# Will this change to a Trainium2 kernel pass its check?

The kernel runs 3 model parts in a row (amd135, samvit, qwen05) on the 8 cores of one Trainium2 chip. It is written with Tile and Bass and kept as a source tree under src/, which a build step joins into one file. The check builds it, runs it in the instruction-level simulator with the race detector on, and compares the outputs with a reference. The source before the change passes.

## The change

~~~diff
--- a/src/amd135/attend.py
+++ b/src/amd135/attend.py
@@ -1,6 +1,6 @@
 from src.common import attention, stream
 from src.common.attention import Chunk, KeyTile, QueryTile
-from src.amd135.config import ORDER
+from src.amd135.config import ACT_STEPS, DVE_STEPS, PE_STEPS
 def chunks(k):
     sb = k.sb
     q, key, v, ident = sb.queries, sb.keys, sb.vals, sb.ident
@@ -32,8 +32,7 @@
     done = attention.finished(k, todo, [k.sb.mask_half])
     with k.tc.tile_critical(name=f"amd{layer}_attend", done=done):
         stream.refill(k, loads, done)
-        attention.pe(k, todo, ORDER)
-        attention.act(k, todo)
-        attention.dve(k, todo)
-        attention.pool(k, todo)
+        attention.pe(k, todo, PE_STEPS)
+        attention.act(k, todo, ACT_STEPS)
+        attention.dve(k, todo, DVE_STEPS)
 
--- a/src/amd135/config.py
+++ b/src/amd135/config.py
@@ -3,8 +3,9 @@
 EPS = 1e-6
 GAIN_A = (0, 6)
 GAIN_M = (12, 18)
-ORDER = [step for steps in (
-    "s0 s1 s2 s3 s4 r0 s5 k0 k1 m0 k2 m1 k3 m2 s6 m3 s7 r1 k4 k5 s8 m4 k6 m5 k7 m6 s9 k8 m7 k9 m8 s10 k10 m9 k11 m10 s11 m11 "
-    "r2 k12 k13 m12 k14 m13 k15 m14 k16 m15 k17 m16 k18 m17 k19 m18 m19",
-) for step in ((w[0], int(w[1:])) for w in steps.split())]
+def steps(text):
+    return [(w[0], int(w[1:])) for w in text.split()]
+PE_STEPS = steps("s0 s1 s2 s3 s4 r0 s5 s6 k0 k1 s7 m0 k2 m1 s8 k3 m2 m3 r1 s9 s10 k4 k5 m4 k6 s11 m5 k7 m6 k8 m7 k9 m8 r2 k10 m9 k11 m10 k12 m11 k13 m12 k14 m13 k15 m14 k16 m15 k17 m16 k18 m17 k19 m18 m19")
+ACT_STEPS = steps("c0 x0 x1 x2 x3 c1 x4 x5 x6 x7 x8 c2 x9 x10 x11 x12 x13 x14 x15 x16 x17 x18 x19")
+DVE_STEPS = steps("t0 t1 t2 t3 t4 t5 t6 t7 t8 n0 t9 t10 t11 n1 n2")
 
--- a/src/amd135/feed.py
+++ b/src/amd135/feed.py
@@ -1,4 +1,4 @@
-from src.common import mlp, norm, outproj, stream
+from src.common import attention, mlp, norm, outproj, stream
 from src.common.mlp import DOWN, EXPAND
 from src.amd135.config import EPS, GAIN_M, PIECES, WIDTH
 def pe(k, w, loads):
@@ -61,7 +61,7 @@
         (s.mix_flipped, 2): [sb.mixF[:], sb.mixH[:]],
         (s.mix_ready, 2): [],
         (s.joined, 2): [sb.mixT[:], w["o"][:]],
-        (s.summed, 2): [],
+        (s.summed, 2): [], (s.cleared, 1): [sb.kq[:]],
         (s.squared, 1): [], (s.scaled, 1): [sb.minus_half[:]], (s.pool_step, 3): [],
         (s.flipped, 2): [sb.xn[:]],
         (s.operand, 2): [sb.gains[:]],
@@ -78,6 +78,7 @@
         pe(k, w, loads)
         act(k, st)
         norm.scale(k, st, WIDTH, EPS, True)
+        attention.clear_rows(k)
         dve(k, st, gain, last)
         stream.refill(k, loads, done)
 
--- a/src/common/arena.py
+++ b/src/common/arena.py
@@ -12,11 +12,9 @@
     "turn_a": ([128, 2, 384], BF),
     "turn_b": ([128, 2, 384], BF),
     "turned": ([128, 4, 384], BF),
-    "send_k": ([64, 8, 2, 128], BF),
-    "send_q": ([64, 8, 192], BF),
+    "send_kq": ([64, 8, 448], BF),
     "send_v": ([128, 8, 130], BF),
-    "keys": ([128, 8, 2, 128], BF),
-    "queries": ([128, 8, 192], BF),
+    "kq": ([128, 8, 448], BF),
     "vals": ([128, 8, 130], BF),
     "probs": ([128, 8, 512], BF),
     "inverse": ([128, 12], F32),
@@ -72,6 +70,8 @@
     assert at <= total, (at, total)
     for i, name in enumerate(("ident", "flip", "mask_q", "mask_k")):
         setattr(put, name, put.tables[:, i, :])
+    put.keys = put.kq[:, :, 0:256].rearrange("p r (s f) -> p r s f", s=2)
+    put.queries = put.kq[:, :, 256:448]
     twos = [nc.alloc_psum_tensor(f"banks{i}{i + 1}", [128, 1024], F32) for i in (0, 2)]
     ones = [nc.alloc_psum_tensor(f"bank{i}", [128, 512], F32) for i in range(4, 8)]
     banks = [t[:, c : c + 512] for t in twos for c in (0, 512)] + [t[:] for t in ones]
--- a/src/common/attention.py
+++ b/src/common/attention.py
@@ -4,6 +4,7 @@
 KeyTile = namedtuple("KeyTile", "lhsT rhs lo hi added values")
 Chunk = namedtuple("Chunk", "queries keys outs")
 PAIRS, KEY_BANKS, MIX_BANKS = ((0, 1), (2, 3)), (4, 5), (6, 7)
+ROW_BANKS = (7, 3, 3)
 PROBS = 8
 def width(ap):
     return ap.size() // ap.shape[0]
@@ -13,6 +14,8 @@
     nc, s = k.nc, k.s
     if i >= 2:
         nc.tensor.wait_ge(s.maxed, i - 1)
+    if i == 11:
+        nc.tensor.wait_ge(s.row_copied, 2)
     for n, rhs in tile.scores:
         bank = k.banks[PAIRS[i % 2][n]]
         more = [a for a in tile.added if a[0] == n]
@@ -26,20 +29,20 @@
     nc.vector.wait_ge(s.scored, i + 1)
     scores = k.whole[PAIRS[i % 2][0]][:, 0 : columns(tile)]
     nc.vector.tensor_reduce(sb.negmax[:, i : i + 1], scores, FREE, OP.max, negate=True).then_inc(s.maxed, 1)
-def maxima_to_rows(k, c, j):
+def maxima_to_rows(k, c):
     nc, sb, s = k.nc, k.sb, k.s
-    if j >= 2:
-        nc.tensor.wait_ge(s.raised, j - 1)
+    if c == 2:
+        nc.tensor.wait_ge(s.row_copied, 2)
+    nc.tensor.wait_ge(s.maxed, 4 * c + 4)
     for n in range(4):
         i = 4 * c + n
-        nc.tensor.wait_ge(s.maxed, i + 1)
-        last = nc.tensor.matmul(k.banks[KEY_BANKS[j % 2]][64:65, 128 * n : 128 * n + 128], lhsT=sb.negmax[:, i : i + 1], rhs=sb.ident, start=True, stop=True)
+        last = nc.tensor.matmul(k.banks[ROW_BANKS[c]][64:65, 128 * n : 128 * n + 128], lhsT=sb.negmax[:, i : i + 1], rhs=sb.ident, start=True, stop=True)
     last.then_inc(s.rowed, 1)
-def copy_rows(k, chunk, c, j):
+def copy_rows(k, chunk, c):
     nc, s = k.nc, k.s
     nc.scalar.wait_ge(s.rowed, c + 1)
     rows = chunk.queries[0].rows
-    src = k.banks[KEY_BANKS[j % 2]][64:65, :]
+    src = k.banks[ROW_BANKS[c]][64:65, :]
     nc.scalar.copy(rows, src.rearrange("o (r f) -> o r f", r=rows.shape[1])).then_inc(s.row_copied, 1)
 def spread(k, t, j, c):
     nc, s = k.nc, k.s
@@ -80,44 +83,43 @@
     for lo, hi, out in chunk.outs:
         last = nc.vector.tensor_tensor(out, sums[lo:hi, :, 0:64], inverse[lo:hi].unsqueeze(2).to_broadcast([hi - lo, 4, 64]), OP.mult)
     last.then_inc(s.normed, 1)
+def placed(chunks):
+    out = []
+    for c, chunk in enumerate(chunks):
+        out += [(chunk, c, len(out))] * len(chunk.keys)
+    return out
 def pe(k, chunks, order):
-    first, of = [], []
-    for c, chunk in enumerate(chunks):
-        first.append(len(of))
-        of += [c] * len(chunk.keys)
+    of = placed(chunks)
     for step, i in order:
         if step == "s":
             score(k, chunks[i // 4].queries[i % 4], i)
         elif step == "r":
-            maxima_to_rows(k, i, first[i])
+            maxima_to_rows(k, i)
         else:
-            c = of[i]
-            t = chunks[c].keys[i - first[c]]
+            chunk, c, first = of[i]
             if step == "k":
-                spread(k, t, i, c)
+                spread(k, chunk.keys[i - first], i, c)
             else:
-                mix(k, t, i, c, first[c])
-def act(k, chunks):
-    j = 0
-    for c, chunk in enumerate(chunks):
-        copy_rows(k, chunk, c, j)
-        for t in chunk.keys:
-            raise_up(k, t, j)
-            j += 1
-def dve(k, chunks):
-    tiles = 0
-    for i in range(4):
-        find_max(k, chunks[0].queries[i], i)
-    for c, chunk in enumerate(chunks):
-        if c < 2:
-            for i in range(4):
-                find_max(k, chunks[c + 1].queries[i], 4 * (c + 1) + i)
-        tiles += len(chunk.keys)
-        normalize(k, chunk, c, tiles)
-def pool(k, chunks):
-    nc, sb, s = k.nc, k.sb, k.s
-    nc.gpsimd.wait_ge(s.spread, sum(len(c.keys) for c in chunks))
-    nc.gpsimd.memset(sb.queries[64:65], 0.0).then_inc(s.cleared, 1)
+                mix(k, chunk.keys[i - first], i, c, first)
+def act(k, chunks, order):
+    of = placed(chunks)
+    for step, i in order:
+        if step == "c":
+            copy_rows(k, chunks[i], i)
+        else:
+            raise_up(k, of[i][0].keys[i - of[i][2]], i)
+def dve(k, chunks, order):
+    ends = [len(chunks[0].keys)]
+    for chunk in chunks[1:]:
+        ends.append(ends[-1] + len(chunk.keys))
+    for step, i in order:
+        if step == "t":
+            find_max(k, chunks[i // 4].queries[i % 4], i)
+        else:
+            normalize(k, chunks[i], i, ends[i])
+def clear_rows(k):
+    k.nc.gpsimd.wait_ge(k.s.scaled, 1)
+    k.nc.gpsimd.memset(k.sb.queries[64:65], 0.0).then_inc(k.s.cleared, 1)
 def finished(k, chunks, constants):
     s, sb, bank = k.s, k.sb, k.whole
     n = sum(len(c.keys) for c in chunks)
@@ -126,18 +128,16 @@
         (s.maxed, 12): [bank[0], bank[2]],
         (s.rowed, 3): [sb.negmax[:]],
         (s.row_copied, 3): [],
-        (s.spread, n): [sb.keys[:], sb.tables[:], *(t[:] for t in constants)],
+        (s.spread, n): [sb.kq[:], sb.tables[:], *(t[:] for t in constants)],
         (s.raised, n): [bank[4], bank[5]],
         (s.mixed, n): [sb.vals[:], sb.probs[:]],
         (s.inverted, 3): [],
         (s.normed, 2): [sb.mix_full[:]],
         (s.normed, 3): [sb.mix_half[:], sb.inverse[:], bank[6], bank[7]],
-        (s.cleared, 1): [sb.queries[:]],
     }
 def prepare(k):
     nc, sb = k.nc, k.sb
-    nc.vector.memset(sb.keys[64:128], 0.0)
-    nc.vector.memset(sb.keys[64:65], 1.0)
-    nc.gpsimd.memset(sb.queries[64:128], 0.0)
+    nc.vector.memset(sb.kq[64:128], 0.0)
+    nc.vector.memset(sb.kq[64:65, :, 0:256], 1.0)
     nc.vector.memset(sb.send_v[:, :, 64:130:65], 1.0)
 
--- a/src/common/exchange.py
+++ b/src/common/exchange.py
@@ -1,25 +1,23 @@
 from src.common.kinds import CORES
 GROUP = [list(range(CORES))]
-SLOTS = 5
+SLOTS = 4
 def open_exchange(k, shared, sems):
     return k.tc.collective(replica_groups=GROUP, shared_outs=[t[:] for t in shared], sems=sems)
 def open_attention(k, more=()):
     sb = k.sb
-    return open_exchange(k, [sb.keys, sb.queries, sb.vals, sb.mixF, sb.mixH, *more], SLOTS + len(more))
+    return open_exchange(k, [sb.kq, sb.vals, sb.mixF, sb.mixH, *more], SLOTS + len(more))
 def send(cc, slot, out, src, pattern, acquire, repeat=False):
     how = {"repeat": pattern} if repeat else {"rearrange": pattern}
     inc = cc.remote_dma_broadcast_einops(out, src, remote_sem=cc.sems[slot], **how)
     cc.wait_inc(cc.sems[slot], inc, acquire=[acquire])
 def send_heads(k, cc):
     sb = k.sb
-    keys = "p r s f -> p r (s f)"
-    send(cc, 0, sb.keys[0:64].rearrange(keys), sb.send_k[:].rearrange(keys), "R p S f -> S p R f", sb.keys[:])
-    send(cc, 1, sb.queries[0:64], sb.send_q[:], "R p S f -> S p R f", sb.queries[:])
-    send(cc, 2, sb.vals[:], sb.send_v[:], "R p S f -> S p R f", sb.vals[:])
+    send(cc, 0, sb.kq[0:64], sb.send_kq[:], "R p S f -> S p R f", sb.kq[:])
+    send(cc, 1, sb.vals[:], sb.send_v[:], "R p S f -> S p R f", sb.vals[:])
 def send_full_mix(k, cc):
-    send(cc, 3, k.sb.mixF[:], k.sb.mix_full[:], "R p S f -> S p R f", k.sb.mixF[:])
+    send(cc, 2, k.sb.mixF[:], k.sb.mix_full[:], "R p S f -> S p R f", k.sb.mixF[:])
 def send_half_mix(k, cc):
-    send(cc, 4, k.sb.mixH[:], k.sb.mix_half[:], "R p S f -> S p R f", k.sb.mixH[:])
+    send(cc, 3, k.sb.mixH[:], k.sb.mix_half[:], "R p S f -> S p R f", k.sb.mixH[:])
 def gather_rows(k, cc, slot, src):
     send(cc, slot, k.sb.gather[:], src, "R p f -> S p R f", k.sb.gather[:], repeat=True)
 
--- a/src/common/qkv.py
+++ b/src/common/qkv.py
@@ -35,14 +35,14 @@
     return t[:, 4 * i : 4 * i + 4].rearrange("q (j t) f -> q j t f", j=2)
 def keys_message(k, copy, i):
     full, half = heads(k.banks[SPLIT_BANK[i]][0:64, 0:384].bitcast(BF), 128)
-    out = k.sb.send_k[:, 4 * i : 4 * i + 4].rearrange("q (j t) s f -> q j t s f", j=2)
-    copy(out[:, :, :, 0, :], full).then_inc(k.s.keys_out, 1)
-    copy(out[:, :, :, 1, :], half.unsqueeze(2).to_broadcast([64, 2, 2, 128])).then_inc(k.s.keys_out, 1)
+    out = four(k.sb.send_kq, i)
+    copy(out[:, :, :, 0:128], full).then_inc(k.s.heads_out, 1)
+    copy(out[:, :, :, 128:256], half.unsqueeze(2).to_broadcast([64, 2, 2, 128])).then_inc(k.s.heads_out, 1)
 def queries_message(k, copy, i):
     full, half = heads(k.banks[SPLIT_BANK[2 + i]][0:64, 0:384].bitcast(BF), 128)
-    out = four(k.sb.send_q, i)
-    copy(out[:, :, :, 0:128], full).then_inc(k.s.queries_out, 1)
-    copy(out[:, :, :, 128:192], half.rearrange("q j (p f) -> q j p f", p=2)).then_inc(k.s.queries_out, 1)
+    out = four(k.sb.send_kq, i)
+    copy(out[:, :, :, 256:384], full).then_inc(k.s.heads_out, 1)
+    copy(out[:, :, :, 384:448], half.rearrange("q j (p f) -> q j p f", p=2)).then_inc(k.s.heads_out, 1)
 def values_message(k, copy, i):
     full, half = heads(k.banks[BANK[4 + i]][:, 0:384], 64)
     out = four(k.sb.send_v, i)
@@ -92,8 +92,7 @@
     done = {
         (s.projected, 6): [w["k"][:], w["q"][:], w["v"][:], sb.hT[:]],
         (s.split, 4): [sb.turned[:], sb.tables[:]],
-        (s.keys_out, 4): [sb.send_k[:], bank[6], bank[7]],
-        (s.queries_out, 4): [sb.send_q[:], bank[0]],
+        (s.heads_out, 8): [sb.send_kq[:], bank[0], bank[6], bank[7]],
         (s.values_out, 4): [sb.send_v[:], bank[4], bank[5]],
         (s.operand, 2): [],
         (s.turned, 4): [bank[2]],
--- a/src/common/signals.py
+++ b/src/common/signals.py
@@ -1,7 +1,7 @@
 from types import SimpleNamespace
 NAMES = (
     "squared scaled pool_step flipped operand "
-    "projected evacuated turn_step turned split keys_out queries_out values_out "
+    "projected evacuated turn_step turned split heads_out values_out "
     "scored maxed rowed row_copied spread raised mixed inverted normed cleared "
     "mix_flipped mix_ready joined summed summed_f gate_done up_done bent bent_twice hid_done hid_flipped hid_ready down_done "
     "down_step centered aggregated"
--- a/src/qwen05/plan.py
+++ b/src/qwen05/plan.py
@@ -47,7 +47,7 @@
     nc, q = k.nc, SimpleNamespace()
     for name, (unit, shape) in PIECES.items():
         setattr(q, name, ring_piece(nc, k.arena, f"qwen_{name}", unit, shape))
-    place_all(k, q, EARLY, k.arena.start["send_k"], k.arena.start["mix_full"])
+    place_all(k, q, EARLY, k.arena.start["send_kq"], k.arena.start["mix_full"])
     place_all(k, q, LATE, FIRST * UNIT, RING_UNITS * UNIT)
     return q
 def place_all(k, q, plan, at, end):
--- a/src/samvit/attend.py
+++ b/src/samvit/attend.py
@@ -1,6 +1,6 @@
 from src.common import attention, stream
 from src.common.attention import Chunk, KeyTile, QueryTile
-from src.samvit.config import ORDER
+from src.samvit.config import ACT_STEPS, DVE_STEPS, PE_STEPS
 def chunks(k):
     sb = k.sb
     q, key, v, pos, hpos, flip = sb.queries, sb.keys, sb.vals, sb.pos_full, sb.pos_half, sb.flip
@@ -28,8 +28,7 @@
     done = attention.finished(k, todo, [k.sb.pos_full, k.sb.pos_half])
     with k.tc.tile_critical(name="sam_attend", done=done):
         stream.refill(k, loads, done)
-        attention.pe(k, todo, ORDER)
-        attention.act(k, todo)
-        attention.dve(k, todo)
-        attention.pool(k, todo)
+        attention.pe(k, todo, PE_STEPS)
+        attention.act(k, todo, ACT_STEPS)
+        attention.dve(k, todo, DVE_STEPS)
 
--- a/src/samvit/config.py
+++ b/src/samvit/config.py
@@ -3,8 +3,9 @@
 GAIN_A, BIAS_A, GAIN_M, BIAS_M = 24, 30, 36, 42
 ROWS = {"q": (0, 0), "k": (0, 768), "v": (0, 1536), "o": (32, 0), "down": (32, 768)}
 ROW_UP = ((64, 0), (64, 512), (64, 1024), (64, 1536), (32, 1536), (32, 2048))
-ORDER = [step for steps in (
-    "s0 s1 s2 s3 s4 r0 s5 k0 k1 m0 k2 m1 s6 k3 m2 s7 m3 r1 s8 k4 k5 m4 s9 k6 m5 k7 m6 s10 m7 s11 "
-    "r2 k8 k9 m8 k10 m9 k11 m10 k12 m11 k13 m12 k14 m13 k15 m14 m15",
-) for step in ((w[0], int(w[1:])) for w in steps.split())]
+def steps(text):
+    return [(w[0], int(w[1:])) for w in text.split()]
+PE_STEPS = steps("s0 s1 s2 s3 s4 r0 s5 s6 k0 k1 s7 m0 k2 r1 m1 k3 s8 m2 m3 s9 k4 k5 s10 m4 k6 s11 m5 k7 r2 m6 m7 k8 k9 m8 k10 m9 k11 m10 k12 m11 k13 m12 k14 m13 k15 m14 m15")
+ACT_STEPS = steps("c0 x0 x1 x2 x3 c1 x4 x5 x6 c2 x7 x8 x9 x10 x11 x12 x13 x14 x15")
+DVE_STEPS = steps("t0 t1 t2 t3 t4 t5 t6 t7 t8 n0 t9 t10 t11 n1 n2")
 
--- a/src/schedule.py
+++ b/src/schedule.py
@@ -78,13 +78,13 @@
             beside=lambda cc: later_tables(k), between=lambda: consts.gains_to_columns(k, k.sb.gains_late, 38, 24, 5),
         )
         transformer(
-            k, lambda: amd_heads.run(k, 1, a1, now(a1, 4, 5)),
-            lambda: amd_attend.run(k, 1, heard(a1, *range(6, 12))),
+            k, lambda: amd_heads.run(k, 1, a1, []),
+            lambda: amd_attend.run(k, 1, heard(a1, *range(4, 12))),
             lambda: amd_feed.run(k, 1, a1, joined(a1, 12, 13, 14, 15) + now(w, *"kqvo"), True),
         )
         transformer(
-            k, lambda: sam_heads.run(k, w, now(w, 4, 5)),
-            lambda: sam_attend.run(k, heard(w, 6, 7, 8, 9)),
+            k, lambda: sam_heads.run(k, w, []),
+            lambda: sam_attend.run(k, heard(w, 4, 5, 6, 7, 8, 9)),
             lambda: sam_feed.run(k, w, joined(w, *range(10, 16))),
             shared=[k.sb.gather], beside=lambda cc: exchange.gather_rows(k, cc, exchange.SLOTS, k.sb.xb[:]), between=lambda: store(k, outs[0]),
         )
~~~

## Review

The diff rewrites parts of src/common/attention.py: it moves maxima rows to the banks named in ROW_BANKS and hands act and dve explicit step lists. Below is the code before the change. Which waits does each step place, and which semaphore does each step raise?

~~~text
$ cat -n src/common/attention.py | sed -n '1,80p'
1	from collections import namedtuple
2	from src.common.kinds import ACT, FREE, OP
3	QueryTile = namedtuple("QueryTile", "parts scores added rows")
4	KeyTile = namedtuple("KeyTile", "lhsT rhs lo hi added values")
5	Chunk = namedtuple("Chunk", "queries keys outs")
6	PAIRS, KEY_BANKS, MIX_BANKS = ((0, 1), (2, 3)), (4, 5), (6, 7)
7	PROBS = 8
8	def width(ap):
9	    return ap.size() // ap.shape[0]
10	def columns(tile):
11	    return sum(width(rhs) for _, rhs in tile.scores)
12	def score(k, tile, i):
13	    nc, s = k.nc, k.s
14	    if i >= 2:
15	        nc.tensor.wait_ge(s.maxed, i - 1)
16	    for n, rhs in tile.scores:
17	        bank = k.banks[PAIRS[i % 2][n]]
18	        more = [a for a in tile.added if a[0] == n]
19	        for lhsT, lo, hi in tile.parts:
20	            last = nc.tensor.matmul(bank[lo:hi, 0 : width(rhs)], lhsT=lhsT, rhs=rhs, start=True, stop=not more)
21	        for m, (_, c, a, b) in enumerate(more):
22	            last = nc.tensor.matmul(bank[:, c : c + width(b)], lhsT=a, rhs=b, start=False, stop=m == len(more) - 1)
23	    last.then_inc(s.scored, 1)
24	def find_max(k, tile, i):
25	    nc, sb, s = k.nc, k.sb, k.s
26	    nc.vector.wait_ge(s.scored, i + 1)
27	    scores = k.whole[PAIRS[i % 2][0]][:, 0 : columns(tile)]
28	    nc.vector.tensor_reduce(sb.negmax[:, i : i + 1], scores, FREE, OP.max, negate=True).then_inc(s.maxed, 1)
29	def maxima_to_rows(k, c, j):
30	    nc, sb, s = k.nc, k.sb, k.s
31	    if j >= 2:
32	        nc.tensor.wait_ge(s.raised, j - 1)
33	    for n in range(4):
34	        i = 4 * c + n
35	        nc.tensor.wait_ge(s.maxed, i + 1)
36	        last = nc.tensor.matmul(k.banks[KEY_BANKS[j % 2]][64:65, 128 * n : 128 * n + 128], lhsT=sb.negmax[:, i : i + 1], rhs=sb.ident, start=True, stop=True)
37	    last.then_inc(s.rowed, 1)
38	def copy_rows(k, chunk, c, j):
39	    nc, s = k.nc, k.s
40	    nc.scalar.wait_ge(s.rowed, c + 1)
41	    rows = chunk.queries[0].rows
42	    src = k.banks[KEY_BANKS[j % 2]][64:65, :]
43	    nc.scalar.copy(rows, src.rearrange("o (r f) -> o r f", r=rows.shape[1])).then_inc(s.row_copied, 1)
44	def spread(k, t, j, c):
45	    nc, s = k.nc, k.s
46	    bank = k.banks[KEY_BANKS[j % 2]]
47	    nc.tensor.wait_ge(s.row_copied, c + 1)
48	    if j >= 2:
49	        nc.tensor.wait_ge(s.raised, j - 1)
50	    last = nc.tensor.matmul(bank[:, t.lo : t.hi], lhsT=t.lhsT, rhs=t.rhs, start=True, stop=not t.added)
51	    for m, (at, a, b) in enumerate(t.added):
52	        last = nc.tensor.matmul(bank[:, at : at + width(b)], lhsT=a, rhs=b, start=False, stop=m == len(t.added) - 1)
53	    last.then_inc(s.spread, 1)
54	def raise_up(k, t, j):
55	    nc, sb, s = k.nc, k.sb, k.s
56	    nc.scalar.wait_ge(s.spread, j + 1)
57	    if j >= PROBS:
58	        nc.scalar.wait_ge(s.mixed, j - PROBS + 1)
59	    nc.scalar.activation(sb.probs[:, j % PROBS, t.lo : t.hi], k.banks[KEY_BANKS[j % 2]][:, t.lo : t.hi], ACT.Exp, scale=0.125).then_inc(s.raised, 1)
60	def mix(k, t, j, c, first):
61	    nc, sb, s = k.nc, k.sb, k.s
62	    bank = k.banks[MIX_BANKS[c % 2]]
63	    nc.tensor.wait_ge(s.raised, j + 1)
64	    if c == 2 and j == first:
65	        nc.tensor.wait_ge(s.normed, 1)
66	    for q in range(t.lo // 128, (t.hi + 127) // 128):
67	        lo = max(t.lo, 128 * q)
68	        last = nc.tensor.matmul(
69	            bank[lo - 128 * q : 128, 65 * q : 65 * q + 65], lhsT=sb.probs[:, j % PROBS, lo : 128 * q + 128], rhs=t.values,
70	            start=j == first and q == 0, stop=True, skip_group_check=True,
71	        )
72	    last.then_inc(s.mixed, 1)
73	def normalize(k, chunk, c, tiles):
74	    nc, sb, s = k.nc, k.sb, k.s
75	    sums = k.banks[MIX_BANKS[c % 2]][:, 0:260].rearrange("p (t f) -> p t f", f=65)
76	    inverse = sb.inverse[:, 4 * c : 4 * c + 4]
77	    nc.vector.wait_ge(s.mixed, tiles)
78	    nc.vector.reciprocal(inverse, sums[:, :, 64]).then_inc(s.inverted, 1)
79	    nc.vector.wait_ge(s.inverted, c + 1)
80	    for lo, hi, out in chunk.outs:
~~~

Those lines showed that score waits only on maxed i - 1, spread on row_copied and raised, and find_max on scored; in the change score gains a row_copied wait at i == 11 alone. From the hunk in src/amd135/attend.py: which query tiles write bank 3, and which memory is rows for each chunk?

~~~text
$ cat -n src/amd135/attend.py | sed -n '1,40p'
1	from src.common import attention, stream
2	from src.common.attention import Chunk, KeyTile, QueryTile
3	from src.amd135.config import ORDER
4	def chunks(k):
5	    sb = k.sb
6	    q, key, v, ident = sb.queries, sb.keys, sb.vals, sb.ident
7	    out = []
8	    for first in (0, 4):
9	        qt, kt = [], []
10	        for b in range(first, first + 4):
11	            scores = [(n, key[:, 4 * n : min(b + 1, 4 * n + 4), 0, :]) for n in range(b // 4 + 1)]
12	            added = [(b // 4, (b % 4) * 128, ident, sb.mask_q)]
13	            qt.append(QueryTile([(q[:, b, 0:128], 0, 128)], scores, added, q[64:65, first : first + 4, 0:128]))
14	        for b in range(first + 4):
15	            lo = max(b - first, 0)
16	            added = [(lo * 128, ident, sb.mask_k)] if b >= first else []
17	            kt.append(KeyTile(key[:, b, 0, :], q[:, first + lo : first + 4, 0:128], lo * 128, 512, added, v[:, b, 0:65]))
18	        out.append(Chunk(qt, kt, [(0, 128, sb.mix_full[:, first : first + 4, :])]))
19	    qt, kt = [], []
20	    for b in range(4):
21	        parts = [(q[:, 2 * b + i, 128:192], 64 * i, 64 * i + 64) for i in range(2)]
22	        scores = [(n, key[:, 4 * n : min(2 * b + 2, 4 * n + 4), 1, :]) for n in range(b // 2 + 1)]
23	        added = [(b // 2, (b % 2) * 256, ident, sb.mask_half[:, 0:256])]
24	        qt.append(QueryTile(parts, scores, added, q[64:65, :, 128:192]))
25	    for b in range(8):
26	        added = [(b * 64, ident, sb.mask_half[:, 256:320])]
27	        kt.append(KeyTile(key[:, b, 1, :], q[:, b:8, 128:192], b * 64, 512, added, v[:, b, 65:130]))
28	    out.append(Chunk(qt, kt, [(64 * i, 64 * i + 64, sb.mix_half[:, i:8:2, :]) for i in range(2)]))
29	    return out
30	def run(k, layer, loads):
31	    todo = chunks(k)
32	    done = attention.finished(k, todo, [k.sb.mask_half])
33	    with k.tc.tile_critical(name=f"amd{layer}_attend", done=done):
34	        stream.refill(k, loads, done)
35	        attention.pe(k, todo, ORDER)
36	        attention.act(k, todo)
37	        attention.dve(k, todo)
38	        attention.pool(k, todo)
~~~

Chunk 0 scores touch n 0, chunk 1 n 0 and 1, chunk 2 n 1 only for b 2 and 3, so in amd s11 is the one chunk 2 tile in bank 3. Hazards: early release of bank 3 at maxed 12; the moved row clear; shared heads_out counts; loads 4 and 5 moved from heads to attend; the Samvit tiles. From the src/schedule.py hunk: what are now, heard and joined, and what runs after each layer?

~~~text
$ cat -n src/schedule.py | sed -n '22,101p'
22	    sam = [(ins[f"samvit_{n}"][:], at - 24) for n, at in (("g_a", sam_config.GAIN_A), ("b_a", sam_config.BIAS_A), ("g_m", sam_config.GAIN_M), ("b_m", sam_config.BIAS_M))]
23	    return sam + [(ins["qwen05_g_a"][:], qwen.GAIN_A - 24), (ins["qwen05_g_m"][:], qwen.GAIN_M - 24)]
24	def prologue(k):
25	    nc, sb, ins = k.nc, k.sb, k.ins
26	    nc.scalar.dma_start(out=sb.xb[:], in_=ins["amd135_x"][:, :])
27	    consts.load_gains(k, sb.gains_raw, nc.scalar, [(ins["amd135_g_a"][:, :], 0), (ins["amd135_g_m"][:, :], 12)])
28	    consts.load_tables(k)
29	    nc.scalar.dma_start(out=sb.cos[:, 0, :], in_=ins["amd135_cos"][:, :])
30	    nc.scalar.dma_start(out=sb.sin[:, 1, :], in_=ins["amd135_sin"][:, :])
31	    nc.vector.tensor_copy(sb.x[:], sb.xb[:])
32	    attention.prepare(k)
33	    consts.gains_to_columns(k, sb.gains_raw, 24, 0, 5)
34	    nc.vector.tensor_copy(sb.cos[:, 1, :], sb.cos[:, 0, :])
35	    nc.vector.tensor_scalar(sb.sin[:, 0, :], sb.sin[:, 1, :], -1.0, None, OP.mult)
36	def later_tables(k):
37	    consts.load_gains(k, k.sb.gains_late, k.nc.gpsimd, gains_late(k.ins))
38	    sam_loads.bias_rows(k)
39	    sam_loads.position_biases(k)
40	    qwen_load.small_tables(k)
41	def store(k, out):
42	    k.nc.sync.dma_start(out=out[:, :].rearrange("(r p) f -> p r f", r=8), in_=k.sb.gather[:])
43	def transformer(k, heads, attend, feed, shared=(), beside=None, between=None):
44	    with exchange.open_attention(k, shared) as cc:
45	        heads()
46	        exchange.send_heads(k, cc)
47	        if beside:
48	            beside(cc)
49	        attend()
50	        exchange.send_full_mix(k, cc)
51	        exchange.send_half_mix(k, cc)
52	    if between:
53	        between()
54	    feed()
55	def run(tc, ins, outs):
56	    nc = tc.nc
57	    arena = open_arena(nc)
58	    k = SimpleNamespace(tc=tc, nc=nc, ins=ins, outs=outs, arena=arena, sb=arena.sb, banks=arena.banks, whole=arena.whole, s=open_signals(tc))
59	    a0, a1, w = amd_loads.pieces(k, 0), amd_loads.pieces(k, 1), sam_loads.pieces(k)
60	    s = k.s
61	    def now(w, *places):
62	        return [(w[p], None, 0) for p in places]
63	    def heard(w, *places):
64	        first, *rest = places
65	        return [(w[first], s.scored, 1)] + now(w, *rest)
66	    def joined(w, *places):
67	        first, *rest = places
68	        return [(w[first], s.joined, 2)] + now(w, *rest)
69	    with tc.manual_schedule(engines=IN_ORDER):
70	        k.pid = nc.gpsimd.partition_id()
71	        k.odd = k.pid % 2
72	        prologue(k)
73	        stream.start(k, "stream", now(a0, *"kqvo"))
74	        transformer(
75	            k, lambda: amd_heads.run(k, 0, a0, []),
76	            lambda: amd_attend.run(k, 0, heard(a0, *range(4, 12))),
77	            lambda: amd_feed.run(k, 0, a0, joined(a0, 12, 13, 14, 15) + now(a1, *"kqvo"), False),
78	            beside=lambda cc: later_tables(k), between=lambda: consts.gains_to_columns(k, k.sb.gains_late, 38, 24, 5),
79	        )
80	        transformer(
81	            k, lambda: amd_heads.run(k, 1, a1, now(a1, 4, 5)),
82	            lambda: amd_attend.run(k, 1, heard(a1, *range(6, 12))),
83	            lambda: amd_feed.run(k, 1, a1, joined(a1, 12, 13, 14, 15) + now(w, *"kqvo"), True),
84	        )
85	        transformer(
86	            k, lambda: sam_heads.run(k, w, now(w, 4, 5)),
87	            lambda: sam_attend.run(k, heard(w, 6, 7, 8, 9)),
88	            lambda: sam_feed.run(k, w, joined(w, *range(10, 16))),
89	            shared=[k.sb.gather], beside=lambda cc: exchange.gather_rows(k, cc, exchange.SLOTS, k.sb.xb[:]), between=lambda: store(k, outs[0]),
90	        )
91	    q = open_plan(k)
92	    qwen_load.weights(k, q)
93	    qwen.cache_transposes(k, q)
94	    qwen.share_input(k, q)
95	    with exchange.open_exchange(k, [k.sb.gather], 1) as cc:
96	        exchange.gather_rows(k, cc, 0, k.sb.xb[:])
97	    store(k, outs[1])
98	    qwen.qkv(k, q)
99	    qwen.own_tokens(k, q)
100	    qwen.attention(k, q)
101	    qwen.out_project(k, q)
~~~

heard gives only its first piece a scored 1 wait, now gives none, and amd heads of layer 0 already runs with an empty list; open_plan runs after sam_feed. From the src/common/qkv.py hunk: which engines raise the counts that heads_out now joins, and does any wait read keys_out or queries_out part way?

~~~text
$ cat -n src/common/qkv.py | sed -n '28,107p'
28	    split_heads(k, 2)
29	    split_heads(k, 3)
30	    project_half(k, 5, w["v"], rows and rows["v"])
31	def heads(ap, n):
32	    v = ap.rearrange("q (j t f) -> q j t f", j=2, t=3)
33	    return v[:, :, 0:3:2, :], v[:, :, 1, :]
34	def four(t, i):
35	    return t[:, 4 * i : 4 * i + 4].rearrange("q (j t) f -> q j t f", j=2)
36	def keys_message(k, copy, i):
37	    full, half = heads(k.banks[SPLIT_BANK[i]][0:64, 0:384].bitcast(BF), 128)
38	    out = k.sb.send_k[:, 4 * i : 4 * i + 4].rearrange("q (j t) s f -> q j t s f", j=2)
39	    copy(out[:, :, :, 0, :], full).then_inc(k.s.keys_out, 1)
40	    copy(out[:, :, :, 1, :], half.unsqueeze(2).to_broadcast([64, 2, 2, 128])).then_inc(k.s.keys_out, 1)
41	def queries_message(k, copy, i):
42	    full, half = heads(k.banks[SPLIT_BANK[2 + i]][0:64, 0:384].bitcast(BF), 128)
43	    out = four(k.sb.send_q, i)
44	    copy(out[:, :, :, 0:128], full).then_inc(k.s.queries_out, 1)
45	    copy(out[:, :, :, 128:192], half.rearrange("q j (p f) -> q j p f", p=2)).then_inc(k.s.queries_out, 1)
46	def values_message(k, copy, i):
47	    full, half = heads(k.banks[BANK[4 + i]][:, 0:384], 64)
48	    out = four(k.sb.send_v, i)
49	    copy(out[:, :, :, 0:64], full).then_inc(k.s.values_out, 1)
50	    copy(out[:, :, :, 65:129], half.unsqueeze(2).to_broadcast([128, 2, 2, 64])).then_inc(k.s.values_out, 1)
51	def act(k, scale):
52	    nc, sb, s = k.nc, k.sb, k.s
53	    def scaled(out, src):
54	        return nc.scalar.copy(out, src) if scale is None else nc.scalar.activation(out, src, ACT.Copy, scale=scale)
55	    if scale is not None:
56	        nc.scalar.wait_ge(s.scaled, 1)
57	    for i in range(4):
58	        nc.scalar.wait_ge(s.projected, i + 1)
59	        scaled((sb.turned if scale is None else sb.raw)[:, i, :], k.banks[BANK[i]][:, 0:384]).then_inc(s.turned if scale is None else s.evacuated, 1)
60	    nc.scalar.wait_ge(s.split, 1)
61	    keys_message(k, nc.scalar.copy, 0)
62	    nc.scalar.wait_ge(s.projected, 5)
63	    values_message(k, scaled, 0)
64	    nc.scalar.wait_ge(s.split, 3)
65	    queries_message(k, nc.scalar.copy, 0)
66	    nc.scalar.wait_ge(s.projected, 6)
67	    values_message(k, scaled, 1)
68	def turn(k, i):
69	    nc, sb, s = k.nc, k.sb, k.s
70	    raw, a, b = (t.rearrange("p (h t e) -> p h t e", h=6, t=2) for t in (sb.raw[:, i, :], sb.turn_a[:, i % 2, :], sb.turn_b[:, i % 2, :]))
71	    nc.vector.wait_ge(s.evacuated, i + 1)
72	    nc.vector.tensor_tensor(a, raw, sb.cos[:].unsqueeze(1).to_broadcast([128, 6, 2, 32]), OP.mult).then_inc(s.turn_step, 1)
73	    for t in range(2):
74	        sin = sb.sin[:, t : t + 1, :].to_broadcast([128, 6, 32])
75	        nc.vector.tensor_tensor(b[:, :, t, :], raw[:, :, 1 - t, :], sin, OP.mult).then_inc(s.turn_step, 1)
76	    nc.vector.wait_ge(s.turn_step, 3 * i + 3)
77	    nc.vector.tensor_tensor(sb.turned[:, i, :], sb.turn_a[:, i % 2, :], sb.turn_b[:, i % 2, :], OP.add).then_inc(s.turned, 1)
78	def dve(k, rotary):
79	    nc, s = k.nc, k.s
80	    for i in (0, 1):
81	        if rotary:
82	            turn(k, i)
83	    for i in (2, 3):
84	        if rotary:
85	            turn(k, i)
86	    nc.vector.wait_ge(s.split, 2)
87	    keys_message(k, nc.vector.tensor_copy, 1)
88	    nc.vector.wait_ge(s.split, 4)
89	    queries_message(k, nc.vector.tensor_copy, 1)
90	def finished(k, w, rotary):
91	    s, sb, bank = k.s, k.sb, k.whole
92	    done = {
93	        (s.projected, 6): [w["k"][:], w["q"][:], w["v"][:], sb.hT[:]],
94	        (s.split, 4): [sb.turned[:], sb.tables[:]],
95	        (s.keys_out, 4): [sb.send_k[:], bank[6], bank[7]],
96	        (s.queries_out, 4): [sb.send_q[:], bank[0]],
97	        (s.values_out, 4): [sb.send_v[:], bank[4], bank[5]],
98	        (s.operand, 2): [],
99	        (s.turned, 4): [bank[2]],
100	    }
101	    if rotary:
102	        done |= {(s.evacuated, 4): [], (s.turn_step, 12): [sb.cos[:], sb.sin[:]]}
103	        done[(s.turned, 4)] += [sb.raw[:], sb.turn_a[:], sb.turn_b[:]]
104	    return done
~~~

The lines of src/schedule.py left open who else names the merged or moved signals and tiles. From the names in the diff: which lines of the whole of src/ still use keys_out, queries_out, send_k, send_q, sb.keys, sb.queries, row_copied, cleared, scaled, attention.pool or SLOTS, beyond those the diff rewrites?

~~~text
$ grep -rnE 'keys_out|queries_out|send_k|send_q|sb\.keys|sb\.queries|s\.row_copied|s\.cleared|s\.scaled|attention\.pool|SLOTS|"keys"|"queries"' src
src/qwen05/plan.py:50:    place_all(k, q, EARLY, k.arena.start["send_k"], k.arena.start["mix_full"])
src/samvit/feed.py:68:        (s.aggregated, 2): [], (s.squared, 1): [], (s.scaled, 1): [sb.minus_half[:]], (s.pool_step, 1): [],
src/samvit/attend.py:6:    q, key, v, pos, hpos, flip = sb.queries, sb.keys, sb.vals, sb.pos_full, sb.pos_half, sb.flip
src/samvit/attend.py:34:        attention.pool(k, todo)
src/samvit/heads.py:12:    done |= {(s.aggregated, 2): [], (s.squared, 1): [], (s.scaled, 1): [], (s.pool_step, 1): [], (s.centered, 2): [sb.xb[:]], (s.flipped, 2): []}
src/schedule.py:89:            shared=[k.sb.gather], beside=lambda cc: exchange.gather_rows(k, cc, exchange.SLOTS, k.sb.xb[:]), between=lambda: store(k, outs[0]),
src/common/norm.py:16:    last.then_inc(s.scaled, 1)
src/common/norm.py:40:    nc.gpsimd.tensor_tensor(st[:, 15:16], st[:, 14:15], k.sb.minus_half[:], OP.pow).then_inc(s.scaled, 1)
src/common/norm.py:43:    nc.vector.wait_ge(s.scaled, 1)
src/common/arena.py:15:    "send_k": ([64, 8, 2, 128], BF),
src/common/arena.py:16:    "send_q": ([64, 8, 192], BF),
src/common/arena.py:18:    "keys": ([128, 8, 2, 128], BF),
src/common/arena.py:19:    "queries": ([128, 8, 192], BF),
src/common/signals.py:4:    "projected evacuated turn_step turned split keys_out queries_out values_out "
src/common/attention.py:43:    nc.scalar.copy(rows, src.rearrange("o (r f) -> o r f", r=rows.shape[1])).then_inc(s.row_copied, 1)
src/common/attention.py:47:    nc.tensor.wait_ge(s.row_copied, c + 1)
src/common/attention.py:120:    nc.gpsimd.memset(sb.queries[64:65], 0.0).then_inc(s.cleared, 1)
src/common/attention.py:128:        (s.row_copied, 3): [],
src/common/attention.py:129:        (s.spread, n): [sb.keys[:], sb.tables[:], *(t[:] for t in constants)],
src/common/attention.py:135:        (s.cleared, 1): [sb.queries[:]],
src/common/attention.py:139:    nc.vector.memset(sb.keys[64:128], 0.0)
src/common/attention.py:140:    nc.vector.memset(sb.keys[64:65], 1.0)
src/common/attention.py:141:    nc.gpsimd.memset(sb.queries[64:128], 0.0)
src/common/exchange.py:3:SLOTS = 5
src/common/exchange.py:8:    return open_exchange(k, [sb.keys, sb.queries, sb.vals, sb.mixF, sb.mixH, *more], SLOTS + len(more))
src/common/exchange.py:16:    send(cc, 0, sb.keys[0:64].rearrange(keys), sb.send_k[:].rearrange(keys), "R p S f -> S p R f", sb.keys[:])
src/common/exchange.py:17:    send(cc, 1, sb.queries[0:64], sb.send_q[:], "R p S f -> S p R f", sb.queries[:])
src/common/qkv.py:38:    out = k.sb.send_k[:, 4 * i : 4 * i + 4].rearrange("q (j t) s f -> q j t s f", j=2)
src/common/qkv.py:39:    copy(out[:, :, :, 0, :], full).then_inc(k.s.keys_out, 1)
src/common/qkv.py:40:    copy(out[:, :, :, 1, :], half.unsqueeze(2).to_broadcast([64, 2, 2, 128])).then_inc(k.s.keys_out, 1)
src/common/qkv.py:43:    out = four(k.sb.send_q, i)
src/common/qkv.py:44:    copy(out[:, :, :, 0:128], full).then_inc(k.s.queries_out, 1)
src/common/qkv.py:45:    copy(out[:, :, :, 128:192], half.rearrange("q j (p f) -> q j p f", p=2)).then_inc(k.s.queries_out, 1)
src/common/qkv.py:56:        nc.scalar.wait_ge(s.scaled, 1)
src/common/qkv.py:95:        (s.keys_out, 4): [sb.send_k[:], bank[6], bank[7]],
src/common/qkv.py:96:        (s.queries_out, 4): [sb.send_q[:], bank[0]],
src/amd135/feed.py:38:    nc.scalar.wait_ge(s.scaled, 1)
src/amd135/feed.py:51:    nc.vector.wait_ge(s.scaled, 1)
src/amd135/feed.py:65:        (s.squared, 1): [], (s.scaled, 1): [sb.minus_half[:]], (s.pool_step, 3): [],
src/amd135/attend.py:6:    q, key, v, ident = sb.queries, sb.keys, sb.vals, sb.ident
(42 lines in all)
~~~

qkv raises the two old counters from scalar and vector, 8 increments in total, and no printed line of the grep (40 of 42) waits on keys_out or queries_out, so the joined count 8 cannot be met part way. From the feed.py hunk: what stands around clear_rows on gpsimd, and on which banks does feed call flip_blocks?

~~~text
$ cat -n src/amd135/feed.py | sed -n '1,80p'
1	from src.common import mlp, norm, outproj, stream
2	from src.common.mlp import DOWN, EXPAND
3	from src.amd135.config import EPS, GAIN_M, PIECES, WIDTH
4	def pe(k, w, loads):
5	    s, sb = k.s, k.sb
6	    outproj.flip_full(k)
7	    outproj.join(k, w["o"], (0, 1, 2, 3))
8	    outproj.flip_half(k)
9	    outproj.join(k, w["o"], (4, 5), None)
10	    for i in range(2):
11	        k.nc.tensor.wait_ge(s.summed, i + 1)
12	        norm.flip_blocks(k, sb.xn, i, 2 + i)
13	    def both(n):
14	        for i, signal in enumerate((s.gate_done, s.up_done)):
15	            stream.arrived(k, w, 4 + 3 * n + i, loads)
16	            mlp.expand(k, n, w[4 + 3 * n + i], EXPAND[n % 2][i], signal, n == 0 and i == 0)
17	    def down(n):
18	        stream.arrived(k, w, 6 + 3 * n, loads)
19	        mlp.contract(k, n, w[6 + 3 * n], n == PIECES - 1)
20	    both(0)
21	    both(1)
22	    mlp.flip_hid(k, 0)
23	    both(2)
24	    down(0)
25	    mlp.flip_hid(k, 1)
26	    both(3)
27	    mlp.flip_hid(k, 2)
28	    down(1)
29	    down(2)
30	    mlp.flip_hid(k, 3)
31	    down(3)
32	def act(k, st):
33	    nc, s, sb = k.nc, k.s, k.sb
34	    outproj.mix_operand(k, nc.scalar.copy, nc.scalar.wait_ge, 0)
35	    outproj.mix_operand(k, nc.scalar.copy, nc.scalar.wait_ge, 1)
36	    nc.scalar.wait_ge(s.summed, 2)
37	    norm.square(k, sb.x[:], sb.hid[:].rearrange("p a f -> p (a f)")[:, 0:768], st)
38	    nc.scalar.wait_ge(s.scaled, 1)
39	    for n in range(PIECES):
40	        mlp.bend_gate(k, n, st[:, 3:4])
41	        if n:
42	            mlp.hid_out(k, n - 1)
43	    mlp.hid_out(k, PIECES - 1)
44	def dve(k, st, gain, last):
45	    nc, s, sb = k.nc, k.s, k.sb
46	    for i in range(2):
47	        nc.vector.wait_ge(s.joined, i + 1)
48	        outproj.residual(k, i, i, s.summed, sb.xn)
49	    for i in range(2):
50	        norm.gain_blocks(k, sb.hT2, gain, i, 2 + i)
51	    nc.vector.wait_ge(s.scaled, 1)
52	    for n in range(PIECES):
53	        mlp.gate_times_up(k, n, st[:, 4:5])
54	    for i, bank in enumerate(DOWN):
55	        nc.vector.wait_ge(s.down_done, 2 * (PIECES - 1) + i + 1)
56	        outproj.residual(k, bank, i, s.summed_f, sb.xb, not last)
57	def run(k, layer, w, loads, last):
58	    s, sb, bank = k.s, k.sb, k.whole
59	    st, gain = sb.stats_m, sb.gains[:, GAIN_M[layer] : GAIN_M[layer] + 6]
60	    done = {
61	        (s.mix_flipped, 2): [sb.mixF[:], sb.mixH[:]],
62	        (s.mix_ready, 2): [],
63	        (s.joined, 2): [sb.mixT[:], w["o"][:]],
64	        (s.summed, 2): [],
65	        (s.squared, 1): [], (s.scaled, 1): [sb.minus_half[:]], (s.pool_step, 3): [],
66	        (s.flipped, 2): [sb.xn[:]],
67	        (s.operand, 2): [sb.gains[:]],
68	        (s.gate_done, PIECES): [w[4 + 3 * n][:] for n in range(PIECES)],
69	        (s.up_done, PIECES): [w[5 + 3 * n][:] for n in range(PIECES)] + [sb.hT2[:]],
70	        (s.bent, PIECES): [], (s.bent_twice, PIECES): [],
71	        (s.hid_done, PIECES): [sb.gated[:], st[:], bank[0], bank[2]],
72	        (s.hid_flipped, PIECES): [sb.hid[:], sb.tables[:]],
73	        (s.hid_ready, PIECES): [bank[4], bank[5]],
74	        (s.down_done, 2 * PIECES): [w[6 + 3 * n][:] for n in range(PIECES)] + [sb.hidT[:]],
75	        (s.summed_f, 2): [sb.x[:], sb.xb[:], bank[6], bank[7]],
76	    }
77	    with k.tc.tile_critical(name=f"amd{layer}_feed", done=done):
78	        pe(k, w, loads)
79	        act(k, st)
80	        norm.scale(k, st, WIDTH, EPS, True)
~~~

The same grep listed two raisers of scaled, src/common/norm.py:16 and :40, and it is the semaphore that the moved clear waits on. From those lines: which engine raises scaled in norm.scale, and how many increments can the new wait for 1 meet?

~~~text
$ cat -n src/common/norm.py | sed -n '1,60p'
1	from src.common.kinds import ACT, BF, OP
2	def square(k, x, junk, st):
3	    k.nc.scalar.activation(junk, x, ACT.Square, accum_out=st[:, 0:1]).then_inc(k.s.squared, 1)
4	def scale(k, st, width, eps, halves):
5	    nc, s, n = k.nc, k.s, st.shape[0]
6	    nc.gpsimd.wait_ge(s.squared, 1)
7	    nc.gpsimd.tensor_scalar(st[:, 1:2], st[:, 0:1], 1.0 / width, eps, OP.mult, OP.add).then_inc(s.pool_step, 1)
8	    nc.gpsimd.wait_ge(s.pool_step, 1)
9	    last = nc.gpsimd.tensor_tensor(st[:, 2:3], st[:, 1:2], k.sb.minus_half[0:n], OP.pow)
10	    if halves:
11	        last.then_inc(s.pool_step, 1)
12	        nc.gpsimd.wait_ge(s.pool_step, 2)
13	        nc.gpsimd.tensor_scalar(st[:, 3:4], st[:, 2:3], 0.5, None, OP.mult).then_inc(s.pool_step, 1)
14	        nc.gpsimd.wait_ge(s.pool_step, 3)
15	        last = nc.gpsimd.tensor_tensor(st[:, 4:5], st[:, 3:4], st[:, 2:3], OP.mult)
16	    last.then_inc(s.scaled, 1)
17	def flip_blocks(k, x, i, bank):
18	    ps = k.banks[bank].bitcast(BF)
19	    for b in range(3):
20	        c = (3 * i + b) * 128
21	        last = k.nc.tensor.transpose(ps[:, b * 128 : b * 128 + 128], x[:, c : c + 128], k.sb.ident)
22	    last.then_inc(k.s.flipped, 1)
23	def gain_blocks(k, hT, gain, i, bank):
24	    nc, s = k.nc, k.s
25	    nc.vector.wait_ge(s.flipped, i + 1)
26	    ps = k.banks[bank][:, 0:192].bitcast(BF).rearrange("p (b t) -> p b t", b=3)
27	    g = gain[:, 3 * i : 3 * i + 3].unsqueeze(2).to_broadcast([128, 3, 128])
28	    nc.vector.tensor_tensor(hT[:, 3 * i : 3 * i + 3, :], ps, g, OP.mult).then_inc(s.operand, 1)
29	def moments(k, x, st):
30	    nc, s = k.nc, k.s
31	    for i in range(2):
32	        nc.vector.bn_stats(st[:, 6 * i : 6 * i + 6], x[:, 384 * i : 384 * i + 384]).then_inc(s.aggregated, 1)
33	    nc.vector.wait_ge(s.aggregated, 2)
34	    nc.vector.bn_aggr(st[:, 12:14], st[:, 0:12]).then_inc(s.squared, 1)
35	def deviation_scale(k, st, eps):
36	    nc, s = k.nc, k.s
37	    nc.gpsimd.wait_ge(s.squared, 1)
38	    nc.gpsimd.tensor_scalar(st[:, 14:15], st[:, 13:14], eps, None, OP.add).then_inc(s.pool_step, 1)
39	    nc.gpsimd.wait_ge(s.pool_step, 1)
40	    nc.gpsimd.tensor_tensor(st[:, 15:16], st[:, 14:15], k.sb.minus_half[:], OP.pow).then_inc(s.scaled, 1)
41	def center(k, x, xn, st):
42	    nc, s = k.nc, k.s
43	    nc.vector.wait_ge(s.scaled, 1)
44	    for i in range(2):
45	        c = slice(384 * i, 384 * i + 384)
46	        nc.vector.tensor_scalar(xn[:, c], x[:, c], st[:, 12:13], st[:, 15:16], OP.subtract, OP.mult).then_inc(s.centered, 1)
47	def gain_bias_blocks(k, hT, gain, bias, i, bank):
48	    nc, s = k.nc, k.s
49	    nc.vector.wait_ge(s.flipped, i + 1)
50	    ps = k.banks[bank][:, 0:192].bitcast(BF)
51	    for b in range(3):
52	        n = 3 * i + b
53	        last = nc.vector.tensor_scalar(hT[:, n, :], ps[:, b * 128 : b * 128 + 128], gain[:, n : n + 1], bias[:, n : n + 1], OP.mult, OP.add)
54	    last.then_inc(s.operand, 1)
~~~

Samvit is the second user of the new orders and no line of its tiles has been printed. From the hunk of src/samvit/attend.py: which Samvit query tiles write bank 3 while r1 or r2 holds its row there, and how many key tiles has each chunk?

~~~text
$ cat -n src/samvit/attend.py | sed -n '1,36p'
1	from src.common import attention, stream
2	from src.common.attention import Chunk, KeyTile, QueryTile
3	from src.samvit.config import ORDER
4	def chunks(k):
5	    sb = k.sb
6	    q, key, v, pos, hpos, flip = sb.queries, sb.keys, sb.vals, sb.pos_full, sb.pos_half, sb.flip
7	    out = []
8	    for first in (0, 4):
9	        qt, kt = [], []
10	        for b in range(first, first + 4):
11	            w, i = b // 2, b % 2
12	            qt.append(QueryTile([(q[:, b, 0:128], 0, 128)], [(0, key[:, 2 * w : 2 * w + 2, 0, :])], [(0, 0, flip, pos[:, i, :])], q[64:65, first : first + 4, 0:128]))
13	            lo = (w * 2 - first) * 128
14	            added = [(lo + 128 * n, pos[:, n, i * 128 : i * 128 + 128], flip) for n in range(2)]
15	            kt.append(KeyTile(key[:, b, 0, :], q[:, 2 * w : 2 * w + 2, 0:128], lo, lo + 256, added, v[:, b, 0:65]))
16	        out.append(Chunk(qt, kt, [(0, 128, sb.mix_full[:, first : first + 4, :])]))
17	    qt, kt = [], []
18	    for w in range(4):
19	        parts = [(q[:, 2 * w + i, 128:192], 64 * i, 64 * i + 64) for i in range(2)]
20	        qt.append(QueryTile(parts, [(0, key[:, 2 * w : 2 * w + 2, 1, :])], [(0, 0, flip, hpos[:])], q[64:65, :, 128:192]))
21	        for i in range(2):
22	            added = [(w * 128, hpos[:, i * 128 : i * 128 + 128], flip)]
23	            kt.append(KeyTile(key[:, 2 * w + i, 1, :], q[:, 2 * w : 2 * w + 2, 128:192], w * 128, w * 128 + 128, added, v[:, 2 * w + i, 65:130]))
24	    out.append(Chunk(qt, kt, [(64 * i, 64 * i + 64, sb.mix_half[:, i:8:2, :]) for i in range(2)]))
25	    return out
26	def run(k, loads):
27	    todo = chunks(k)
28	    done = attention.finished(k, todo, [k.sb.pos_full, k.sb.pos_half])
29	    with k.tc.tile_critical(name="sam_attend", done=done):
30	        stream.refill(k, loads, done)
31	        attention.pe(k, todo, ORDER)
32	        attention.act(k, todo)
33	        attention.dve(k, todo)
34	        attention.pool(k, todo)
~~~

Samvit scores have n 0 alone, so bank 3 is free there, with 4, 4 and 8 key tiles. scaled is raised once, by gpsimd's last operation, and the clear follows on gpsimd. flip_blocks in feed puts PE transposes on bank 3. From refill in both attend files: how does stream order the moved loads and their signals?

~~~text
$ cat -n src/common/stream.py | sed -n '1,60p'
1	from src.common.arena import ring_piece
2	UNITS = (0, 3, 6, 9) + tuple(range(12, 36, 2))
3	class Piece:
4	    def __init__(self, k, name, place, shape, loads, unit=None):
5	        self.tensor = ring_piece(k.nc, k.arena, name, UNITS[place] if unit is None else unit, shape)
6	        self.place = place
7	        self.loads = [(cut(self.tensor), src) for cut, src in loads]
8	    def __getitem__(self, index):
9	        return self.tensor[index]
10	def rows_of(src):
11	    return src.rearrange("(b p) n -> p b n", p=128)
12	def whole(t):
13	    return t[:]
14	def head_rows(src):
15	    heads = src.rearrange("(j t e) n -> e j t n", j=4, t=3)
16	    return [
17	        (lambda t: t[0:64, 0:4, :], heads[:, :, 0, :]), (lambda t: t[64:128, 0:4, :], heads[:, :, 2, :]),
18	        (lambda t: t[0:64, 4:6, :], heads[:, 0:4:2, 1, :]), (lambda t: t[64:128, 4:6, :], heads[:, 1:4:2, 1, :]),
19	    ]
20	def start(k, name, loads):
21	    done = {}
22	    with k.tc.tile_critical(name=name, done=done):
23	        refill(k, loads, done)
24	def arrived(k, w, place, loads):
25	    if any(piece is w[place] for piece, _, _ in loads):
26	        k.nc.tensor.wait_ge(k.s.ring[w[place].place], 16 * len(w[place].loads))
27	def refill(k, loads, done):
28	    for piece, signal, count in loads:
29	        if signal is not None:
30	            k.nc.sync.wait_ge(signal, count)
31	        sem = k.s.ring[piece.place]
32	        for out, src in piece.loads:
33	            k.nc.sync.dma_start(out=out, in_=src).then_inc(sem, 16)
34	        done[(sem, 16 * len(piece.loads))] = [piece[:]]
~~~

The diff makes kq one tile with two views and qwen05/plan.py:50 places its early pieces from the start of the send tile, as the grep showed. From the hunk of src/common/arena.py: where do kq and its neighbours lie, and how are banks made?

~~~text
$ cat -n src/common/arena.py | sed -n '1,80p'
1	from types import SimpleNamespace
2	from src.common.kinds import BF, BYTES, F32, U8
3	UNIT = 3072
4	RING_UNITS = 36
5	FIXED = UNIT * RING_UNITS
6	RESIDENT = {
7	    "x": ([128, 768], F32),
8	    "xb": ([128, 768], BF),
9	    "xn": ([128, 896], BF),
10	    "hT": ([128, 6, 128], BF),
11	    "raw": ([128, 4, 384], BF),
12	    "turn_a": ([128, 2, 384], BF),
13	    "turn_b": ([128, 2, 384], BF),
14	    "turned": ([128, 4, 384], BF),
15	    "send_k": ([64, 8, 2, 128], BF),
16	    "send_q": ([64, 8, 192], BF),
17	    "send_v": ([128, 8, 130], BF),
18	    "keys": ([128, 8, 2, 128], BF),
19	    "queries": ([128, 8, 192], BF),
20	    "vals": ([128, 8, 130], BF),
21	    "probs": ([128, 8, 512], BF),
22	    "inverse": ([128, 12], F32),
23	    "mix_full": ([128, 8, 64], BF),
24	    "mix_half": ([64, 8, 64], BF),
25	    "mixF": ([128, 8, 64], BF),
26	    "mixH": ([64, 8, 64], BF),
27	    "mixT": ([128, 6, 128], BF),
28	    "hT2": ([128, 6, 128], BF),
29	    "gated": ([128, 2, 512], F32),
30	    "hid": ([128, 2, 512], BF),
31	    "hidT": ([128, 3, 4, 128], BF),
32	    "stats_a": ([128, 16], F32),
33	    "stats_m": ([128, 16], F32),
34	    "stats_q": ([64, 16], F32),
35	    "minus_half": ([128, 1], F32),
36	    "negmax": ([128, 12], BF),
37	    "tables": ([128, 4, 128], BF),
38	    "ones": ([128, 128], BF),
39	    "mask_half": ([128, 320], BF),
40	    "cos": ([128, 2, 32], BF),
41	    "sin": ([128, 2, 32], BF),
42	    "gains_raw": ([24, 128], BF),
43	    "gains_late": ([38, 128], BF),
44	    "gains": ([128, 64], F32),
45	    "rows": ([65, 2560], BF),
46	    "qwen_rows": ([1, 1152], BF),
47	    "qwen_cos": ([16, 2, 32], BF),
48	    "qwen_sin": ([16, 2, 32], BF),
49	    "own_cols": ([16, 2], BF),
50	    "own_rows": ([2, 16], BF),
51	    "sum_cores": ([128, 16], BF),
52	    "pos_full": ([128, 2, 256], BF),
53	    "pos_half": ([128, 256], BF),
54	    "gather": ([128, 8, 768], BF),
55	    "cacheT": ([128, 2, 2048], BF),
56	}
57	def size_of(shape, kind):
58	    size = BYTES[kind]
59	    for n in shape[1:]:
60	        size *= n
61	    return (size + 31) // 32 * 32
62	def open_arena(nc):
63	    base = (nc.sbuf_base + 31) // 32 * 32
64	    total = nc.sbuf_usable_end // 32 * 32 - base
65	    nc.alloc_sbuf_tensor("arena", [128, total], U8)
66	    put, start = SimpleNamespace(), {}
67	    at = FIXED
68	    for name, (shape, kind) in RESIDENT.items():
69	        start[name] = at
70	        setattr(put, name, nc.alloc_sbuf_tensor_at(name, shape, kind, offset=base + at))
71	        at += size_of(shape, kind)
72	    assert at <= total, (at, total)
73	    for i, name in enumerate(("ident", "flip", "mask_q", "mask_k")):
74	        setattr(put, name, put.tables[:, i, :])
75	    twos = [nc.alloc_psum_tensor(f"banks{i}{i + 1}", [128, 1024], F32) for i in (0, 2)]
76	    ones = [nc.alloc_psum_tensor(f"bank{i}", [128, 512], F32) for i in range(4, 8)]
77	    banks = [t[:, c : c + 512] for t in twos for c in (0, 512)] + [t[:] for t in ones]
78	    whole = [t[:] for t in twos for _ in range(2)] + [t[:] for t in ones]
79	    return SimpleNamespace(base=base, total=total, start=start, sb=put, banks=banks, whole=whole)
80	def ring_piece(nc, arena, name, unit, shape, kind=BF):
~~~

Both clear_rows and the early end of bank 3 at maxed 12 hang on what a done entry promises to the next block. From the tile_critical call in src/amd135/feed.py: which lines of docs/ define tile_critical and its done map?

~~~text
$ grep -rnE 'tile_critical|done=|manual_schedule' docs
(library or docs, not printed)
~~~

arena.py:78 makes whole[2] both halves of banks 2 and 3, freed at maxed 12 though copy_rows 2 reads bank 3 later; refill accepts an empty list. The docs grep pointed to 02-tile.md lines 118 to 160, values counted from section entry. From refill and IN_ORDER: who else calls refill or arrived, which engines are in order, and does anything memset PSUM?

~~~text
$ grep -rnE 'refill\(|arrived\(|IN_ORDER|memset\(' src
src/qwen05/layer.py:67:    nc.vector.memset(q.t_q_blocks[:], 0.0)
src/qwen05/load.py:18:        nc.vector.memset(t[:, :, FF:640], 0.0)
src/samvit/feed.py:15:        stream.arrived(k, w, 4 + 2 * n, loads)
src/samvit/feed.py:18:        stream.arrived(k, w, 5 + 2 * n, loads)
src/samvit/feed.py:80:        stream.refill(k, loads, done)
src/samvit/attend.py:30:        stream.refill(k, loads, done)
src/samvit/heads.py:14:        stream.refill(k, loads, done)
src/schedule.py:20:IN_ORDER = {mybir.EngineType.PE, mybir.EngineType.Activation, mybir.EngineType.SP, mybir.EngineType.Pool}
src/schedule.py:69:    with tc.manual_schedule(engines=IN_ORDER):
src/common/stream.py:23:        refill(k, loads, done)
src/common/stream.py:24:def arrived(k, w, place, loads):
src/common/stream.py:27:def refill(k, loads, done):
src/common/consts.py:25:    nc.vector.memset(sb.ones[:], 1.0)
src/common/consts.py:26:    nc.vector.memset(sb.minus_half[:], -0.5)
src/common/attention.py:120:    nc.gpsimd.memset(sb.queries[64:65], 0.0).then_inc(s.cleared, 1)
src/common/attention.py:139:    nc.vector.memset(sb.keys[64:128], 0.0)
src/common/attention.py:140:    nc.vector.memset(sb.keys[64:65], 1.0)
src/common/attention.py:141:    nc.gpsimd.memset(sb.queries[64:128], 0.0)
src/common/attention.py:142:    nc.vector.memset(sb.send_v[:, :, 64:130:65], 1.0)
src/amd135/feed.py:15:            stream.arrived(k, w, 4 + 3 * n + i, loads)
src/amd135/feed.py:18:        stream.arrived(k, w, 6 + 3 * n, loads)
src/amd135/feed.py:82:        stream.refill(k, loads, done)
src/amd135/attend.py:34:        stream.refill(k, loads, done)
src/amd135/heads.py:12:        stream.refill(k, loads, done)
~~~

The grep showed refill in all the heads, attend and feed files, arrived in the two feed files alone, Pool and PE among the in-order engines, and every memset target in src/common named through sb. Left partly open: Tile's entry waits were not read beyond the grep of the docs. Does the check agree that the changed kernel passes?

## Verdict

1. Rows leave bank 4 for 7, 3, 3. r0: k0 waits row_copied 1 (attention.py:47) before m4 writes bank 7. r1: maxed 8 frees bank 3 from t7; in amd only s11 of chunk 2 reaches n 1 on banks 2/3 (amd attend.py:22), and it waits row_copied 2, as does r2. Samvit scores use n 0 alone.
2. Weightiest risk: finished frees whole[2], banks 2 and 3 (arena.py:78), at maxed 12, before copy_rows 2 reads bank 3. PE waits row_copied 3 at the first spread of chunk 2, and the PE transposes of amd feed on bank 3 in norm.py:17-22 come later in PE's order. No race.
3. Step lists: n0 needs m3, which precedes s10 and s11; c2 needs r2, which precedes m9 in amd and m6 in Samvit; x8 and x6 precede c2. No cycle.
4. The clear moves to feed behind scaled, raised once (norm.py:16). scaled follows joined on PE, after every spread. (cleared,1) lists kq, so the next exchange likely waits; that Tile rule was not read. Remote sends into kq write rows 0 to 63, the clear row 64.
5. heads_out totals 8, no partial wait. 448 columns equal 256 + 192, so later offsets stay.
6. Loads 4 and 5 start later; refill adds their done entries, and layer 0 does this already.

Forecast: passes.

## The check

~~~text
tile_stack_amd135_samvit_qwen05.py: 27 modules, 1364 lines
Relative error of output 0 in the simulator: 6.249e-03
Relative error of output 1 in the simulator: 7.863e-03
Relative error of output 2 in the simulator: 8.676e-03
1 passed
~~~

## What the pass rests on

The kernel passed; the outputs agree within 8.676e-03, and the entry waits of Tile stay unread. The wait at i == 11 is doubled by k4, which waits row_copied 2 earlier in both PE lists, so the weight lies on the bank of r1. Does moving r1 from bank 3 to bank 2, the bank of s9, make the check fail?

ROW_BANKS puts the r1 row in bank 3, which s9 does not touch: chunk 2 tiles with n 0 alone write bank 0 or bank 2. In bank 2, s9 on PE follows r1 in the amd list with a wait on maxed 8 alone, already met by r1, and writes partition 64 while copy_rows 1 on ACT reads it. No semaphore orders that read before s9, since the waits on row_copied 2 come later. The race detector should report a RaceCondition between s9 and the copy.

~~~diff
--- a/src/common/attention.py
+++ b/src/common/attention.py
@@ -4,7 +4,7 @@
 KeyTile = namedtuple("KeyTile", "lhsT rhs lo hi added values")
 Chunk = namedtuple("Chunk", "queries keys outs")
 PAIRS, KEY_BANKS, MIX_BANKS = ((0, 1), (2, 3)), (4, 5), (6, 7)
-ROW_BANKS = (7, 3, 3)
+ROW_BANKS = (7, 2, 3)
 PROBS = 8
 def width(ap):
     return ap.size() // ap.shape[0]
~~~

The build should succeed and the simulator should stop in the first amd attend block, likely with a PsumBankConflict on the tensor of banks 2 and 3, between the s9 matmul on PE and the copy_rows 1 read on ACT.

~~~text
tile_stack_amd135_samvit_qwen05.py: 27 modules, 1364 lines
E   concourse.bass_interp.WorkerRaceCondition: Worker process crashed during simulation: 1 (exit code 1), 2 (exit code 1), 3 (exit code 1), 4 (exit code 1), 5 (exit code 1), 6 (exit code 1), 7 (exit code 1), 8 (exit code 1)
E   Worker 1 raised bass_rust.PsumBankConflict: PSUM bank conflict (core 0): Activation READ(banks23) and the earlier PE WRITE(banks23) both use PSUM bank 2, partitions 64-95, and nothing orders them: the earlier instruction is PE instruction #120 and engine Activation is only synchronized with PE instructions through #117. Two engines may not access one 2048-byte PSUM bank within the same 32-partition quadrant at the same time, reads included and whether or not their bytes overlap (here partitions 0-127 on PE and 64-64 on Activation): the bank is one single-ported RAM per partition and the hardware does not arbitrate. On trn2 the NEFF runs to completion and NRT reports TRAINIUM_NC_ERROR_TYPE_PSUM_COLLISION (NRT_EXEC_COMPLETED_WITH_ERR, code 1004), a colliding read can return corrupted data and a colliding Activation or DVE write is mostly dropped; measured for every pairing of a PE write, an Activation read or write and a DVE read or write in one block, clean across quadrants and across banks. Order the two with a semaphore wait, or put them on different banks. (neuron-cc's schedule
E   Prior Instruction I-487 :  PE Matmult out=[dt.float32@banks23_set+256:[[1024, 128], [1, 256]]] in=[dt.bfloat16@timed_kernel/mask_half_124_set:[[320, 128], [1, 256]], dt.bfloat16@timed_kernel/tables_122_set:[[512, 128], [1, 128]]] start_tensor_calc=False stop_tensor_calc=True tile_size=(128, 128) tile_position=(0, 0)  update:S[scored]++1 layer=timed_kernel
E   Current Instruction I-641 : ACT TensorCopy wait:S[turned]>=4 out=[dt.bfloat16@timed_kernel/kq_104_set+231424:[[3584, 1], [448, 4], [1, 128]]] in=[dt.float32@banks23_set+65536:[[1024, 1], [1, 512]]]  update:S[row_copied]++1 layer=timed_kernel
E   Prior WRITE AP: PhysicalAccessPattern(ap=[[1024, 128], [1, 256]], offset=256, dtype=dt.float32, dynamic_ap_info=None, memref='banks23', memsetref='banks23_set', shape_register=None, bass_ap=None)
E   Current READ AP: PhysicalAccessPattern(ap=[[1024, 1], [1, 512]], offset=65536, dtype=dt.float32, dynamic_ap_info=None, memref='banks23', memsetref='banks23_set', shape_register=None, bass_ap=None)
E   Prior Instruction Traceback:
E     File "test_sim_stack_amd135_samvit_qwen05.py", line 1161, in test_tile_stack_amd135_samvit_qwen05
E       _rtest()
E     File "test_sim_stack_amd135_samvit_qwen05.py", line 867, in test_tile_stack_amd135_samvit_qwen05
E       _ret = tile_stack_amd135_samvit_qwen05_kernel(tc, ins, outs)
E     File "src/main.py:16, in tile_stack_amd135_samvit_qwen05_kernel
E       schedule__run(tc, ins, outs)
E     File "src/schedule.py:74, in schedule__run
E       schedule__transformer(
E     File "src/schedule.py:49, in schedule__transformer
E       attend()
E     File "src/schedule.py:76, in <lambda>
E       lambda: amd135_attend__run(k, 0, heard(a0, *range(4, 12))),
E     File "src/amd135/attend.py:35, in amd135_attend__run
E       common_attention__pe(k, todo, amd135_config__PE_STEPS)
E     File "src/common/attention.py:95, in common_attention__pe
E       common_attention__score(k, chunks[i // 4].queries[i % 4], i)
E     File "src/common/attention.py:25, in common_attention__score
E       last = nc.tensor.matmul(bank[:, c : c + common_attention__width(b)], lhsT=a, rhs=b, start=False, stop=m == len(more) - 1)
E   Current Instruction Traceback:
E     File "test_sim_stack_amd135_samvit_qwen05.py", line 1161, in test_tile_stack_amd135_samvit_qwen05
E       _rtest()
E     File "test_sim_stack_amd135_samvit_qwen05.py", line 867, in test_tile_stack_amd135_samvit_qwen05
E       _ret = tile_stack_amd135_samvit_qwen05_kernel(tc, ins, outs)
E     File "src/main.py:16, in tile_stack_amd135_samvit_qwen05_kernel
E       schedule__run(tc, ins, outs)
E     File "src/schedule.py:74, in schedule__run
E       schedule__transformer(
E     File "src/schedule.py:49, in schedule__transformer
E       attend()
E     File "src/schedule.py:76, in <lambda>
E       lambda: amd135_attend__run(k, 0, heard(a0, *range(4, 12))),
E     File "src/amd135/attend.py:36, in amd135_attend__run
E       common_attention__act(k, todo, amd135_config__ACT_STEPS)
...
E       common_attention__copy_rows(k, chunks[i], i)
E     File "src/common/attention.py:46, in common_attention__copy_rows
E       nc.scalar.copy(rows, src.rearrange("o (r f) -> o r f", r=rows.shape[1])).then_inc(s.row_copied, 1)
E   (The other workers' errors are in this exception's `raised`, and on stderr.)
1 failed
~~~

## Why

In src/common/attention.py, ROW_BANKS puts the r1 row in bank 3. Among the chunk 2 query tiles of src/amd135/attend.py, s11 alone writes that bank; PE reaches s11 and r2 after k4, which waits for row_copied 2, and score adds the same wait at i == 11. With r1 in bank 2, the run failed with PsumBankConflict: nothing ordered the s9 matmul and the Activation copy of the row. This bears out the bank of r1; the runs do not isolate the i == 11 wait, the moved clear or the merged heads_out.

In the source before the change and in the version that passed, PE waited for a maxima row's row_copied count before its next write to that row's bank; in the failed run, s9 wrote bank 2 after r1 and before PE's wait for row_copied 2.

Read before the verdict: src/common/attention.py:1-80, src/amd135/attend.py:1-40, src/schedule.py:22-101, src/common/qkv.py:28-107, src/amd135/feed.py:1-80, src/common/norm.py:1-60, src/samvit/attend.py:1-36, src/common/stream.py:1-60, src/common/arena.py:1-80.
